# Will this change to a Trainium2 kernel pass its check?

The kernel runs 3 model parts in a row (fnetl, yuan, dsdec) on the 8 cores of one Trainium2 chip. It is written with Tile and Bass and kept as a source tree under src/, which a build step joins into one file. The check builds it, runs it in the instruction-level simulator with the race detector on, and compares the outputs with a reference. The source before the change passes.

## The change

~~~diff
--- a/src/dsdec/stage_ffn.py
+++ b/src/dsdec/stage_ffn.py
@@ -47,11 +47,12 @@
         dve.hold(nc.tensor, made)
         for part in range(2):
             out = a.bank(3 + part, KD // 2 * B).rearrange("p (m t) -> p m t", m=KD // 2)
-            for m in range(KD // 2):
-                for k in range(len(FT)):
-                    rows = FT[k][1]
-                    w = a["WDN"][:rows, k, cols(KD // 2 * part + m)]
-                    ins = nc.tensor.matmul(out[:, m, :], w, a["HID3"][:rows, k, :], start=k == 0, stop=k == len(FT) - 1)
+            last = len(FT) - 1
+            for m, k in [(m, k) for m in range(KD // 2) for k in range(last)] + [(m, last) for m in range(KD // 2)]:
+                w = a["WDN"][: FT[k][1], k, cols(KD // 2 * part + m)]
+                ins = nc.tensor.matmul(
+                    out[:, m, :], w, a["HID3"][: FT[k][1], k, :], start=k == 0, stop=k == last, skip_group_check=True
+                )
             line, engine = (act, nc.scalar) if part else (dve, nc.vector)
             copy = nc.scalar.copy if part else nc.vector.tensor_copy
             pe.hold(engine, pe.tick(ins))
--- a/src/yuan/attend.py
+++ b/src/yuan/attend.py
@@ -74,7 +74,7 @@
         return self.kit.pe.tick(ins)
 def run(kit, s):
     nc, a, pe, act, dve = kit.nc, kit.arena, kit.pe, kit.act, kit.dve
-    p, heads = Projection(kit), [Head(kit, 0), Head(kit, 1)]
+    p, heads = Projection(kit, s), [Head(kit, 0), Head(kit, 1)]
     p.raw(0)
     p.raw(1)
     p.turn(0)
--- a/src/yuan/project.py
+++ b/src/yuan/project.py
@@ -5,12 +5,13 @@
 ORDER = (("WK", 0), ("WQ", 0), ("WK", 1), ("WQ", 1))
 RAW, TURNED, VALUES = (0, 1), (2, 3), (2, 3, 4)
 class Projection:
-    def __init__(self, kit):
+    def __init__(self, kit, s):
         self.kit, a = kit, kit.arena
         self.z = a["GZ"][:].rearrange("p r (k t) -> p r k t", k=KZ)
         self.products, self.turns, self.turned, self.values_out = [], [], [], []
         by_block = a["GZC"][:].rearrange("p k (r t) -> p k r t", r=8)
         self.by_block = kit.dve.tick(kit.nc.vector.tensor_copy(by_block, self.z.rearrange("p r k t -> p k r t")))
+        s.ends(kit.dve, *a.get("GZ", "GZC"))
     def raw(self, j):
         kit, (name, head) = self.kit, ORDER[j]
         nc, a, pe, dve = kit.nc, kit.arena, kit.pe, kit.dve
--- a/src/yuan/stage_attention.py
+++ b/src/yuan/stage_attention.py
@@ -5,7 +5,7 @@
 def run(kit):
     nc, a, pe, act, dve = kit.nc, kit.arena, kit.pe, kit.act, kit.dve
     with kit.section("yuan_attention") as s:
-        kit.warm(s, 7, 5)
+        kit.warm(s, 7, 2)
         mixed = attend.run(kit, s)
         kit.stream.feed(until="WU", after=(pe, 2))
         act.hold(nc.tensor, mixed)
@@ -20,6 +20,6 @@
         s.last()
         s.ends(pe, *a.get("AB", "QK", "V", "P", "PTT", "MIX", "WO", "CB"))
         s.ends(act, *a.get("QK", "V", "P", "PTT", "MIX", "STAT"))
-        s.ends(dve, *a.get("GZ", "GZC", "AB", "COS2", "SIN2", "V", "P", "PTT", "STAT"))
+        s.ends(dve, *a.get("AB", "COS2", "SIN2", "V", "P", "PTT", "STAT"))
         s.ends_all(pe, act, dve)
 
~~~

## Review

The diff moves the dve end of GZ and GZC to just after a copy in the Projection constructor, reorders the WDN matmuls, and changes the third argument of kit.warm from 5 to 2. Which lines of src name GZ, GZC, self.z or by_block, and so read or place these tiles?

~~~text
$ grep -rnE 'GZC?\b|self\.z\b|by_block|def (ends|ends_all|warm|last|section|hold|tick|get|bank)\b' src
src/schedule.py:45:    send(gather(flat(a["ZN"]), a["GZ"][:]), to_root(a["Y0R"][:80, :], a["Y0G"][:], lambda r: a["Y0G"][:, r, :]))
src/common/section.py:13:    def ends(self, line, *tensors):
src/common/section.py:15:    def ends_all(self, *lines):
src/common/section.py:20:    def last(self):
src/common/kit.py:18:    def section(self, name):
src/common/kit.py:20:    def warm(self, s, bank, microseconds):
src/common/arena.py:28:    def get(self, *names):
src/common/arena.py:30:    def bank(self, i, cols, *, rows=128, at=0, dtype=mybir.dt.float32):
src/common/lines.py:6:    def tick(self, instruction):
src/common/lines.py:10:    def hold(self, engine, count=None):
src/common/stream.py:47:    def hold(self, engine, *keys):
src/common/plan.py:78:    "GZ": ("IN", 0, (128, 8, 320), bf),
src/common/plan.py:79:    "GZC": ("IN", 5120, (128, 8, 320), bf),
src/yuan/project.py:10:        self.z = a["GZ"][:].rearrange("p r (k t) -> p r k t", k=KZ)
src/yuan/project.py:12:        by_block = a["GZC"][:].rearrange("p k (r t) -> p k r t", r=8)
src/yuan/project.py:13:        self.by_block = kit.dve.tick(kit.nc.vector.tensor_copy(by_block, self.z.rearrange("p r k t -> p k r t")))
src/yuan/project.py:22:            ins = nc.tensor.matmul(out, w, self.z[:, :, k, :], start=k == 0, stop=k == KZ - 1)
src/yuan/project.py:46:            z = kit.arena["GZC"][:, k, first : first + count]
src/yuan/stage_attention.py:23:        s.ends(dve, *a.get("GZ", "GZC", "AB", "COS2", "SIN2", "V", "P", "PTT", "STAT"))
src/yuan/attend.py:84:    s.ends(pe, *a.get("GZ", "WK", "WQ"))
src/yuan/attend.py:95:    dve.hold(nc.tensor, p.by_block)
src/yuan/attend.py:99:    s.ends(pe, *a.get("GZC", "WV"))
~~~

The grep showed readers of GZ at src/yuan/project.py line 22 and of GZC at line 46, placements in src/common/plan.py lines 78-79, and pe ends in src/yuan/attend.py lines 84 and 99. Which other tensors in the plan share the IN region and overlap those bytes?

~~~text
$ cat -n src/common/plan.py | sed -n '1,80p'
1	from concourse import mybir
2	bf, f32 = mybir.dt.bfloat16, mybir.dt.float32
3	REGIONS = {
4	    "K": 7552,
5	    "A": 44032,
6	    "B": 32768,
7	    "C": 24576,
8	    "D": 16384,
9	    "F": 27648,
10	    "H": 12288,
11	    "OUT": 10240,
12	    "IN": 10240,
13	    "W1": 2560,
14	    "W2": 6144,
15	    "W6": 4864,
16	    "W7": 1280,
17	    "W8": 1280,
18	    "W9": 1664,
19	    "W11": 4096,
20	    "W12": 768,
21	    "W13": 2304,
22	}
23	PLACES = {
24	    "CB": ("K", 0, (128, 640), bf),
25	    "ONES_B": ("K", 1280, (128, 128), bf),
26	    "IDF": ("K", 1536, (128, 128), f32),
27	    "VECB": ("K", 2048, (128, 108), bf),
28	    "YGA": ("K", 2272, (128, 16), f32),
29	    "EPS": ("K", 2336, (128, 1), f32),
30	    "TURN3": ("K", 2368, (128, 2), bf),
31	    "COS2": ("K", 2400, (128, 320), bf),
32	    "SIN2": ("K", 3040, (128, 320), bf),
33	    "M3": ("K", 3680, (128, 128), bf),
34	    "STAT": ("K", 4064, (128, 64), f32),
35	    "LNR": ("K", 4320, (128, 160), f32),
36	    "GCR": ("K", 4960, (3, 512), bf),
37	    "QP": ("K", 5984, (128, 5, 3, 32), bf),
38	    "MASK": ("K", 7488, (128, 1), f32),
39	    "ZERO": ("K", 6976, (128, 256), bf),
40	    "X": ("A", 0, (128, 5, 1024), bf),
41	    "CD": ("A", 10240, (128, 8, 1024), bf),
42	    "SD": ("A", 26624, (128, 8, 1024), bf),
43	    "CT": ("C", 0, (128, 2, 640), bf),
44	    "X1R": ("C", 0, (128, 8, 80), f32),
45	    "CTT": ("C", 2560, (128, 5, 160), bf),
46	    "PT": ("C", 4160, (128, 8, 2, 80), bf),
47	    "XO": ("C", 6720, (128, 1024), bf),
48	    "TABF": ("C", 8768, (128, 512), f32),
49	    "VECR": ("C", 10816, (128, 128), bf),
50	    "CSN": ("C", 11584, (80, 2, 4, 64), bf),
51	    "Y0R": ("C", 13120, (128, 1024), bf),
52	    "H1": ("C", 15360, (128, 4, 640), bf),
53	    "WU1": ("D", 0, (128, 8, 512), bf),
54	    "WD1": ("D", 8192, (128, 4, 1024), bf),
55	    "FOLD": ("H", 0, (128, 4, 256), bf),
56	    "VS": ("W1", 0, (128, 8, 80), f32),
57	    "CV": ("W2", 0, (128, 8, 80), f32),
58	    "SQ": ("W2", 2560, (128, 8, 80), bf),
59	    "X1B0": ("W2", 3840, (128, 4, 80), bf),
60	    "X1B1": ("W2", 4480, (128, 4, 80), bf),
61	    "VB": ("W7", 0, (128, 8, 80), bf),
62	    "Y0T": ("W8", 0, (128, 8, 80), bf),
63	    "Y0G": ("F", 0, (80, 8, 1024), bf),
64	    "SUM0": ("H", 2048, (128, 8, 320), bf),
65	    "SUM1": ("H", 7168, (128, 8, 320), bf),
66	    "OUT0": ("OUT", 0, (128, 8, 320), bf),
67	    "OUT1": ("OUT", 5120, (128, 8, 320), bf),
68	    "IN0": ("IN", 0, (128, 8, 320), bf),
69	    "IN1": ("IN", 5120, (128, 8, 320), bf),
70	    "WG": ("A", 0, (128, 16, 688), bf),
71	    "WU": ("A", 22016, (128, 16, 688), bf),
72	    "WQ": ("B", 0, (128, 16, 256), bf),
73	    "WK": ("B", 8192, (128, 16, 256), bf),
74	    "WV": ("B", 16384, (128, 16, 256), bf),
75	    "WO": ("B", 24576, (128, 2, 2048), bf),
76	    "WDN": ("C", 0, (128, 6, 2048), bf),
77	    "ZN": ("W12", 0, (128, 8, 40), bf),
78	    "GZ": ("IN", 0, (128, 8, 320), bf),
79	    "GZC": ("IN", 5120, (128, 8, 320), bf),
80	    "PTT": ("D", 0, (128, 2, 3, 320), bf),
~~~

Lines 68-69 and 78-79 of src/common/plan.py put IN0 on the bytes of GZ and IN1 on the bytes of GZC, so a wait for the GZ and GZC readers matters there. What do ends, ends_all and last in src/common/section.py, found by the first grep, do with a line and its tensors?

~~~text
$ cat -n src/common/section.py | sed -n '1,60p'
1	class Section:
2	    def __init__(self, kit, name):
3	        self.kit, self.done = kit, {}
4	        self.guard = kit.tc.tile_critical(name=name, done=self.done)
5	    def __enter__(self):
6	        for line in self.kit.lines:
7	            line.n = 0
8	        self.kit.arena.touched.clear()
9	        self.kit.arena.used.clear()
10	        self.kit.stream.enter(self)
11	        self.guard.__enter__()
12	        return self
13	    def ends(self, line, *tensors):
14	        self.at(line.sem, line.n, tensors)
15	    def ends_all(self, *lines):
16	        for line in lines:
17	            self.ends(line, *(self.kit.arena.banks[i] for i in sorted(self.kit.arena.touched)))
18	    def at(self, sem, value, tensors):
19	        self.done.setdefault((sem, value), []).extend(t[:] for t in tensors)
20	    def last(self):
21	        for line in self.kit.lines:
22	            if line.n:
23	                line.chain()
24	                line.tick(line.engine.nop())
25	                self.at(line.sem, line.n, ())
26	    def __exit__(self, *exc):
27	        listed = {t.name for tensors in self.done.values() for t in tensors}
28	        missing = {name for name in self.kit.arena.used if self.kit.arena.placed[name].name not in listed}
29	        assert exc[0] or not missing, f"done= leaves out {sorted(missing)}: the section would drain"
30	        for line in self.kit.lines:
31	            assert exc[0] or not line.n or (line.sem, line.n) in self.done, "last() is missing"
32	        return self.guard.__exit__(*exc)
~~~

What order does the pe end at line 84 of src/yuan/attend.py, named by the first grep, have against the matmuls that read GZ, and against the moved dve end?

~~~text
$ cat -n src/yuan/attend.py | sed -n '18,97p'
18	    def score(self):
19	        kit, nc, a = self.kit, self.kit.nc, self.kit.arena
20	        k, q, ident = keys(kit, self.head), queries(kit, self.head), a["CB"]
21	        for i, (first, rows) in enumerate(TT):
22	            s = a.bank(SCORES[self.head][i], first + rows, rows=rows)
23	            nc.tensor.matmul(s, q[:, first : first + rows], k[:, : first + rows], start=True, stop=False)
24	            causal = ident[:rows, CAUSAL : CAUSAL + rows]
25	            ins = nc.tensor.matmul(s[:, first : first + rows], ident[:rows, :rows], causal, start=False, stop=True)
26	            self.scored.append(kit.pe.tick(ins))
27	    def maxima(self):
28	        kit, nc = self.kit, self.kit.nc
29	        for i, (first, rows) in enumerate(TT):
30	            kit.pe.hold(nc.vector, self.scored[i])
31	            s = kit.arena.bank(SCORES[self.head][i], first + rows, rows=rows)
32	            self.found.append(kit.dve.tick(nc.vector.tensor_reduce(self.low[:rows, i : i + 1], s, AX.X, ALU.max, negate=True)))
33	    def exponentials(self):
34	        kit, nc = self.kit, self.kit.nc
35	        for i, (first, rows) in enumerate(TT):
36	            kit.dve.hold(nc.scalar, self.found[i])
37	            s = kit.arena.bank(SCORES[self.head][i], first + rows, rows=rows)
38	            ins = nc.scalar.activation(
39	                self.weights(i), s, ACTF.Exp, bias=self.low[:rows, i : i + 1], accum_out=self.total[:rows, i : i + 1]
40	            )
41	            self.raised.append(kit.act.tick(ins))
42	    def normalise(self):
43	        kit, nc = self.kit, self.kit.nc
44	        for i, (_, rows) in enumerate(TT):
45	            kit.act.hold(nc.vector, self.raised[i])
46	            kit.dve.tick(nc.vector.reciprocal(self.rate[:rows, i : i + 1], self.total[:rows, i : i + 1]))
47	        for i, (_, rows) in enumerate(TT):
48	            kit.dve.hold(nc.vector, kit.dve.n - 2 + i if i == 0 else kit.dve.n)
49	            w = self.weights(i)
50	            self.scaled.append(kit.dve.tick(nc.vector.tensor_scalar_mul(w, w, self.rate[:rows, i : i + 1])))
51	    def turn(self):
52	        kit, nc, a = self.kit, self.kit.nc, self.kit.arena
53	        flat = a.bank(TURNED[self.head], 600, dtype=mybir.dt.bfloat16)
54	        for i, (first, rows) in enumerate(TT):
55	            kit.dve.hold(nc.tensor, self.scaled[i])
56	            for j in range(i + 1):
57	                at, cols = STARTS[j] + first - TT[j][0], TT[j][1]
58	                block = a["P"][:rows, self.head, i, TT[j][0] : TT[j][0] + cols]
59	                ins = nc.tensor.transpose(flat[:cols, at : at + rows], block, a["CB"][:rows, :rows])
60	        return kit.pe.tick(ins)
61	    def turned_leave(self, full, line, engine):
62	        kit, a = self.kit, self.kit.arena
63	        copy = kit.nc.scalar.copy if line is kit.act else kit.nc.vector.tensor_copy
64	        flat = a.bank(TURNED[self.head], 600, dtype=mybir.dt.bfloat16)
65	        kit.pe.hold(engine, full)
66	        for j, (first, rows) in enumerate(TT):
67	            ins = copy(a["PTT"][:rows, self.head, j, : T - first], flat[:rows, STARTS[j] : STARTS[j] + T - first])
68	        return line.tick(ins)
69	    def mix(self):
70	        a, out = self.kit.arena, self.kit.arena.bank(MIXED[self.head], T)
71	        for j, (first, rows) in enumerate(TT):
72	            v = a["V"][:rows, j, 128 * self.head : 128 * self.head + 128]
73	            ins = self.kit.nc.tensor.matmul(out[:, first:], v, a["PTT"][:rows, self.head, j, : T - first], start=j == 0, stop=j == 2)
74	        return self.kit.pe.tick(ins)
75	def run(kit, s):
76	    nc, a, pe, act, dve = kit.nc, kit.arena, kit.pe, kit.act, kit.dve
77	    p, heads = Projection(kit), [Head(kit, 0), Head(kit, 1)]
78	    p.raw(0)
79	    p.raw(1)
80	    p.turn(0)
81	    p.raw(2)
82	    p.turn(1)
83	    p.raw(3)
84	    s.ends(pe, *a.get("GZ", "WK", "WQ"))
85	    p.turn(2)
86	    act.hold(nc.tensor, p.turned[1])
87	    heads[0].score()
88	    heads[0].maxima()
89	    heads[0].exponentials()
90	    p.turn(3)
91	    act.hold(nc.tensor, p.turned[3])
92	    dve.hold(nc.tensor, p.products[3])
93	    heads[1].score()
94	    heads[1].maxima()
95	    dve.hold(nc.tensor, p.by_block)
96	    full = [p.values(0), p.values(1)]
97	    act.hold(nc.tensor, heads[0].raised[0])
~~~

Section.ends records the line's current count and ends_all adds touched banks; src/yuan/attend.py keeps the pe end of GZ at line 84, after raw(3), while the dve end, moved into the Projection constructor, would now carry a low count. What does tick in src/common/lines.py, found by the first grep, increment, and does chain or hold protect an intermediate count?

~~~text
$ cat -n src/common/lines.py | sed -n '1,50p'
1	class Line:
2	    def __init__(self, tc, engine, name):
3	        self.engine = engine
4	        self.sem = tc.alloc_semaphore(f"line_{name}")
5	        self.n = 0
6	    def tick(self, instruction):
7	        instruction.then_inc(self.sem, 1)
8	        self.n += 1
9	        return self.n
10	    def hold(self, engine, count=None):
11	        engine.wait_ge(self.sem, self.n if count is None else count)
12	    def chain(self):
13	        self.engine.wait_ge(self.sem, self.n)
~~~

In src/common/lines.py tick adds 1 and hold waits for at least a count, so an early dve end names whatever count follows the by_block copy. What does warm in src/common/kit.py, line 20 of the first grep, issue for its microseconds, and does it tick a line or touch a bank?

~~~text
$ cat -n src/common/kit.py | sed -n '1,50p'
1	from src.common.arena import Arena
2	from src.common.exchange import Exchange
3	from src.common.lines import Line
4	from src.common.section import Section
5	from src.common.stream import Stream
6	class Kit:
7	    def __init__(self, tc, ins, outs):
8	        self.tc, self.nc, self.ins, self.outs = tc, tc.nc, ins, outs
9	        nc = tc.nc
10	        self.pe = Line(tc, nc.tensor, "pe")
11	        self.act = Line(tc, nc.scalar, "act")
12	        self.dve = Line(tc, nc.vector, "dve")
13	        self.pool = Line(tc, nc.gpsimd, "pool")
14	        self.lines = (self.pe, self.act, self.dve, self.pool)
15	        self.arena = Arena(nc)
16	        self.stream = Stream(tc)
17	        self.exchange = Exchange(tc)
18	    def section(self, name):
19	        return Section(self, name)
20	    def warm(self, s, bank, microseconds):
21	        nc, zero = self.nc, self.arena["ZERO"]
22	        for _ in range(round(microseconds / 0.11)):
23	            ins = nc.tensor.matmul(self.arena.bank(bank, 256), zero[:, :128], zero[:], start=True, stop=True)
24	        self.pe.tick(ins)
25	        s.ends(self.pe, zero)
~~~

warm ends on one pe tick whatever its count, and touches bank 7 only by matmul with start and stop. The open hazards are the early dve end before IN0 or IN1 reuse, and the start bits of groups left open in one bank. Where does src use skip_group_check, IN0, IN1 or WDN?

~~~text
$ grep -rnE 'skip_group_check|"IN[01]"|f"IN|"WDN"|"HID3"|"GZC?"|allow_|\bKD\b.*=|"IN"' src
src/schedule.py:29:    halves = (gather(flat(kit.arena[f"{name}{part}"]), kit.arena[f"IN{part}"][:]) for part in range(2))
src/schedule.py:45:    send(gather(flat(a["ZN"]), a["GZ"][:]), to_root(a["Y0R"][:80, :], a["Y0G"][:], lambda r: a["Y0G"][:, r, :]))
src/schedule.py:48:    with kit.exchange.over(*a.get("SUM0", "SUM1", "IN0", "IN1", "RATE")):
src/schedule.py:55:    rows = [scatter(a[f"OUT{part}"][:], a[f"IN{part}"][:]) for part in range(2)]
src/schedule.py:78:    send(*(to_root(flat(a[f"FS{part}"]), a[f"IN{part}"][:], lambda r, part=part: a[f"IN{part}"][:, r, 0:192]) for part in range(2)))
src/common/plan.py:12:    "IN": 10240,
src/common/plan.py:68:    "IN0": ("IN", 0, (128, 8, 320), bf),
src/common/plan.py:69:    "IN1": ("IN", 5120, (128, 8, 320), bf),
src/common/plan.py:76:    "WDN": ("C", 0, (128, 6, 2048), bf),
src/common/plan.py:78:    "GZ": ("IN", 0, (128, 8, 320), bf),
src/common/plan.py:79:    "GZC": ("IN", 5120, (128, 8, 320), bf),
src/common/plan.py:131:    "HID3": ("W9", 1344, (128, 6, 24), bf),
src/fnetl/config.py:3:KD, KT = D // 128, T // 128
src/fnetl/stage_ffn.py:31:        got = a[f"IN{part}"][:].rearrange("p r (k t) -> p r k t", k=4)
src/fnetl/stage_ffn.py:86:        s.ends(pe, *a.get("IN0", "IN1", "WU1"))
src/fnetl/dft.py:27:                start=i == 0 and m % 3 == 0, stop=i == KT - 1, skip_group_check=True,
src/fnetl/dft.py:50:            value(m), a["XO"][:80, cols(m)], ident[:80, :80], start=m % 4 == 0, stop=False, skip_group_check=True
src/fnetl/dft.py:59:            last = k == KD - 1 and c == 1
src/fnetl/dft.py:62:                    value(m), a[place][:, k, cols(m)], pt[:, k, c, :], start=False, stop=last, skip_group_check=True
src/dsdec/config.py:3:KD = D // 128
src/dsdec/stage_out.py:21:        out = a.bank(1, KD * B).rearrange("p (m t) -> p m t", m=KD)
src/dsdec/stage_ffn.py:45:            made = dve.tick(nc.vector.tensor_tensor(a["HID3"][:rows, blocks, :], gated, up, MULT))
src/dsdec/stage_ffn.py:49:            out = a.bank(3 + part, KD // 2 * B).rearrange("p (m t) -> p m t", m=KD // 2)
src/dsdec/stage_ffn.py:53:                    w = a["WDN"][:rows, k, cols(KD // 2 * part + m)]
src/dsdec/stage_ffn.py:54:                    ins = nc.tensor.matmul(out[:, m, :], w, a["HID3"][:rows, k, :], start=k == 0, stop=k == len(FT) - 1)
src/dsdec/stage_ffn.py:61:        s.ends(pe, *a.get("X3T", "GO", "CB", "SQ3", "ONES_B", "WG3", "WU3", "HID3", "WDN"))
src/dsdec/stage_ffn.py:63:        s.ends(dve, *a.get("X4", "H3T", "LNR", "VECB", "SG3", "GT3", "HID3"))
src/dsdec/stage_finish.py:11:                ins = nc.tensor.matmul(total, a["CB"][:, :128], a[f"IN{part}"][:, r, 0:192], start=r == 0, stop=r == 7)
src/dsdec/stage_finish.py:22:        s.ends(pe, *a.get("IN0", "IN1", "CB", "Y2T"))
src/dsdec/loads.py:28:    wd, src = a["WDN"], ins["dsdec_w_down"]
src/yuan/config.py:3:KD = D // 128
src/yuan/project.py:10:        self.z = a["GZ"][:].rearrange("p r (k t) -> p r k t", k=KZ)
src/yuan/project.py:12:        by_block = a["GZC"][:].rearrange("p k (r t) -> p k r t", r=8)
src/yuan/project.py:46:            z = kit.arena["GZC"][:, k, first : first + count]
src/yuan/stage_ffn.py:11:        parts = [a[f"IN{part}"][:].rearrange("p r (k t) -> p r k t", k=KD // 2) for part in range(2)]
src/yuan/stage_ffn.py:49:        s.ends(pe, *a.get("IN0", "IN1", "WG", "WU"))
src/yuan/stage_ffn.py:57:                    nc.tensor.matmul(out, a["WDN"][:, k, cols(m)], a["HID"][:, k, :], start=k == 0, stop=False)
src/yuan/stage_ffn.py:61:                nc.tensor.matmul(out, a["WDN"][half, len(FT) - 1, cols(m)], a["HID"][half, len(FT) - 1, :], start=False, stop=False)
src/yuan/stage_ffn.py:73:        kit.stream.hold(nc.tensor, "WDN")
src/yuan/stage_ffn.py:74:        evacuate.by_receiver(kit, s, KD, (4, 5, 6, 7, 0, 1, 2, 3), product, per_part=8, tokens=ROWS, after_part=last_rows)
(49 lines in all)
~~~

The grep listed src/fnetl/dft.py lines 27, 50 and 62 as the other skip_group_check users: line 27 starts where i == 0 and m % 3 == 0, line 50 where m % 4 == 0, and line 62 has start=False, whereas the diff sets start for each m at k == 0. In src/fnetl/dft.py, do several groups share one bank while open, and how many starts does that bank get?

~~~text
$ cat -n src/fnetl/dft.py | sed -n '10,68p'
10	    hold(nc.tensor, "CT0", "CT1")
11	    turned = a.bank(0, 800, dtype=mybir.dt.bfloat16)
12	    for i in range(KT):
13	        for c in range(2):
14	            at = 80 * (2 * i + c)
15	            ins = nc.tensor.transpose(turned[:, at : at + 80], a["CT"][:80, c, 128 * i : 128 * i + 128], ident[:80, :80])
16	    pe.hold(nc.vector, pe.tick(ins))
17	    ct_ready = dve.tick(nc.vector.tensor_copy(ctt[:].rearrange("p i t -> p (i t)"), turned))
18	    dve.hold(nc.tensor, ct_ready)
19	    full = {}
20	    for i in range(KT):
21	        if i % 2 == 0:
22	            hold(nc.tensor, f"X{i}")
23	        for m in range(KD):
24	            bank, at = BANK_OF[m]
25	            ins = nc.tensor.matmul(
26	                a.bank(bank, 160, at=at), a["X"][:, i, cols(m)], ctt[:, i, :],
27	                start=i == 0 and m % 3 == 0, stop=i == KT - 1, skip_group_check=True,
28	            )
29	            if i == KT - 1 and (m % 3 == 2 or m == KD - 1):
30	                full[bank] = pe.tick(ins)
31	    ready = {}
32	    for bank, count in full.items():
33	        line, engine = (act, nc.scalar) if bank % 2 else (dve, nc.vector)
34	        first, blocks = 3 * (bank - 1), min(3, KD - 3 * (bank - 1))
35	        both = a.bank(bank, 160 * blocks).rearrange("p (m c t) -> p m c t", m=blocks, c=2)
36	        pe.hold(engine, count)
37	        if line is act:
38	            nc.scalar.copy(pt[:, first : first + blocks, 0, :], both[:, :, 0, :])
39	            ins = nc.scalar.mul(pt[:, first : first + blocks, 1, :], both[:, :, 1, :], -1.0)
40	        else:
41	            nc.vector.tensor_copy(pt[:, first : first + blocks, 0, :], both[:, :, 0, :])
42	            ins = nc.vector.tensor_scalar_mul(pt[:, first : first + blocks, 1, :], both[:, :, 1, :], -1.0)
43	        ready[bank] = (line, line.tick(ins))
44	    meanwhile()
45	    def value(m):
46	        return a.bank(V_BANKS[m // 4], ROWS, at=ROWS * (m % 4))
47	    hold(nc.tensor, "XO")
48	    for m in range(KD):
49	        nc.tensor.matmul(
50	            value(m), a["XO"][:80, cols(m)], ident[:80, :80], start=m % 4 == 0, stop=False, skip_group_check=True
51	        )
52	    for k in range(KD):
53	        if k % 3 == 0:
54	            line, count = ready[BANK_OF[k][0]]
55	            line.hold(nc.tensor, count)
56	        for c, place in enumerate(("CD", "SD")):
57	            if k % 2 == 0:
58	                hold(nc.tensor, f"{place}{k}")
59	            last = k == KD - 1 and c == 1
60	            for m in range(KD):
61	                ins = nc.tensor.matmul(
62	                    value(m), a[place][:, k, cols(m)], pt[:, k, c, :], start=False, stop=last, skip_group_check=True
63	                )
64	                if last and m % 4 == 3:
65	                    pe.tick(ins)
66	    return pe.n - 1, pe.n
~~~

src/fnetl/dft.py keeps several m groups open in one bank and gives each bank one start, the first block with i == 0 at lines 23-28 and m % 4 == 0 at line 50. Which pages or library lines state what a matmul start bit marks in a PSUM bank, beyond its own output columns?

~~~text
$ grep -rnE 'zero.?region|pending.?zero|skip_group_check|start=True|start_tensor|accumulat.* (bank|2 ?KB|region)|start flag|start bit' docs
(library or docs, not printed)
~~~

The grep pointed to docs/trainium-docs/memories/02-psum.md lines 13-14, 126, 156 and 173: a start=True matmul clears the has_written bits of its whole bank on the quadrants it writes, so a group still open there loses its partial sum at its following start=False matmul, and with the group check skipped no error message reports it. In src/dsdec/stage_ffn.py, do all m of a part share one bank, and does anything rescue their partial sums?

~~~text
$ cat -n src/dsdec/stage_ffn.py | sed -n '1,66p'
1	from concourse import mybir
2	from src.common import norm
3	from src.common.layout import cols
4	from src.dsdec import small_norm
5	from src.dsdec.config import B, FT, KD
6	ACTF, MULT = mybir.ActivationFunctionType, mybir.AluOpType.mult
7	def run(kit):
8	    nc, a, pe, act, dve = kit.nc, kit.arena, kit.pe, kit.act, kit.dve
9	    with kit.section("dsdec_ffn") as s:
10	        ident, total = a["CB"][:, :128], a.bank(0, KD * B)
11	        nc.tensor.matmul(total, ident, a["X3T"][:], start=True, stop=False)
12	        kit.warm(s, 4, 3)
13	        for r in range(8):
14	            ins = nc.tensor.matmul(total, ident, a["GO"][:, r, :], start=False, stop=r == 7)
15	        x4 = total.rearrange("p (m t) -> p m t", m=KD)
16	        pe.hold(nc.vector, pe.tick(ins))
17	        scaled = small_norm.scaled(kit, s, x4, "dsdec_g_m")
18	        dve.hold(nc.scalar, scaled)
19	        dve.hold(nc.tensor, scaled)
20	        gates, ups = ([a.bank(bank, 3 * B).rearrange("p (m t) -> p m t", m=3) for bank in banks] for banks in ((1, 6), (2, 7)))
21	        tail, full = FT[5][1], []
22	        for m, (first, count) in enumerate(FT):
23	            at = 64 if count == tail else 0
24	            outs = (gates[m // 3][:count, m % 3, :], "WG3"), (ups[m // 3][at : at + count, m % 3, :], "WU3")
25	            for k in range(KD):
26	                for out, name in outs:
27	                    ins = nc.tensor.matmul(out, a[name][:, k, first : first + count], a["H3T"][:, k, :], start=k == 0, stop=k == KD - 1)
28	            if m == 0:
29	                known, rate = small_norm.rate(kit, x4, a.bank(5, B))
30	                nc.scalar.preload_act_table(ACTF.Silu)
31	                act.hold(nc.vector, known)
32	                dve.tick(nc.vector.tensor_copy(a["X4"][:], x4))
33	            if m % 3 == 2:
34	                full.append(pe.tick(ins))
35	        dve.chain()
36	        for half, rows, at, m in ((0, 128, 0, slice(0, 3)), (1, 128, 0, slice(0, 2)), (1, tail, 64, slice(2, 3))):
37	            pe.hold(nc.vector, full[half])
38	            blocks, count = slice(m.start + 3 * half, m.stop + 3 * half), m.stop - m.start
39	            gate, up, gated = a["GT3"][:rows, 0, blocks, :], a["GT3"][:rows, 1, blocks, :], a["SG3"][:rows, blocks, :]
40	            over = norm.over(rate[:rows], count)
41	            dve.hold(nc.scalar, dve.tick(nc.vector.tensor_tensor(gate, gates[half][:rows, m, :], over, MULT)))
42	            dve.tick(nc.vector.tensor_tensor(up, ups[half][at : at + rows, m, :], over, MULT))
43	            act.hold(nc.vector, act.tick(nc.scalar.activation(gated, gate, ACTF.Silu)))
44	            dve.chain()
45	            made = dve.tick(nc.vector.tensor_tensor(a["HID3"][:rows, blocks, :], gated, up, MULT))
46	        s.ends(pe, a["H3T"])
47	        dve.hold(nc.tensor, made)
48	        for part in range(2):
49	            out = a.bank(3 + part, KD // 2 * B).rearrange("p (m t) -> p m t", m=KD // 2)
50	            for m in range(KD // 2):
51	                for k in range(len(FT)):
52	                    rows = FT[k][1]
53	                    w = a["WDN"][:rows, k, cols(KD // 2 * part + m)]
54	                    ins = nc.tensor.matmul(out[:, m, :], w, a["HID3"][:rows, k, :], start=k == 0, stop=k == len(FT) - 1)
55	            line, engine = (act, nc.scalar) if part else (dve, nc.vector)
56	            copy = nc.scalar.copy if part else nc.vector.tensor_copy
57	            pe.hold(engine, pe.tick(ins))
58	            line.tick(copy(a[f"FS{part}"][:], out))
59	            s.ends(line, a[f"FS{part}"])
60	        s.last()
61	        s.ends(pe, *a.get("X3T", "GO", "CB", "SQ3", "ONES_B", "WG3", "WU3", "HID3", "WDN"))
62	        s.ends(act, *a.get("SQ3", "LNR", "EPS", "SG3", "GT3"))
63	        s.ends(dve, *a.get("X4", "H3T", "LNR", "VECB", "SG3", "GT3", "HID3"))
64	        s.ends_all(pe, act, dve)
~~~

src/dsdec/stage_ffn.py line 49 takes one bank per part for all m, FT has index 5 at line 21, and nothing rescues the sums before the copy at line 58. The early GZ and GZC end is still open. How does lib treat several done entries naming one tensor at tile_critical?

~~~text
$ grep -rnE 'tile_critical|\bdone\b' lib/concourse
(library or docs, not printed)
~~~

The grep pointed to lib/concourse/tile_rust.pyi lines 849-854, where tile_critical takes the done dictionary, without showing how several entries combine. What does the text from line 849 on say about a tensor listed under two semaphores?

~~~text
$ cat -n lib/concourse/tile_rust.pyi | sed -n '849,925p'
(library or docs, not printed)
~~~

The signature at lib/concourse/tile_rust.pyi lines 849-855 did not show how two done entries for one tensor combine, so that question stays open. The start bits are settled: src/dsdec/stage_ffn.py puts all m of a part in one bank. What does the check report for the changed kernel?

## Verdict

1. Old src/dsdec/stage_ffn.py lines 50-54 finished all k of one m before the next m started. The change runs k below last for each m, then k == last for each m, and keeps start at k == 0 for each m.
2. Line 49 gives each part one bank for all m. docs/trainium-docs/memories/02-psum.md lines 14, 126 and 156 say that a start clears the accumulate bits of the whole bank on the written quadrants. The start of m + 1 therefore clears the bits of m, and the late k == last matmul of m overwrites its partial sum. Within each part, the last m alone keeps its whole sum.
3. src/fnetl/dft.py lines 27 and 50 keep groups open together with one start per bank. skip_group_check=True exempts the WDN matmuls from the group check; line 173 of that page says that, with the check skipped, a start that clears the bits of another group gives wrong numbers, which a comparison with a reference finds and no error message reports. The copy at line 58 takes the damaged sums into FS.
4. GZ and GZC share bytes with IN0 and IN1 (src/common/plan.py lines 68-69, 78-79). The early dve end follows the by_block tick, the dve's one access in the printed lines; the pe ends at src/yuan/attend.py lines 84 and 99 remain. How Tile joins both entries was not seen, so this hazard is open but likely harmless.
5. The shorter warm still ticks once (src/common/kit.py lines 22-25), so counts stay.
6. The overwritten sums weigh most: wrong values.

Forecast: wrong values.

## The check

~~~text
tile_stack_fnetl_yuan_dsdec.py: 41 modules, 1834 lines
Relative error of output 0 in the simulator: 2.731e-03
Relative error of output 1 in the simulator: 6.372e-03
Relative error of output 2 in the simulator: 3.557e-01
E   AssertionError: relative error 3.556535e-01 > 2e-2 in output 2
E   assert 0.35565349717095684 < 0.02
1 failed
~~~

## Finding the cause

The check reported output 2 at relative error 3.557e-01 and outputs 0 and 1 under 2e-2, which fits a fault in one network's numbers. Which output does src write from the FS tiles or dsdec stages, and what do the changed matmul lines now hold?

~~~text
$ grep -rnE 'outs\[|outs\.|outs =|HID3|k == last|last = len\(FT\)|"FS[01]"|f"FS|Y2T|OUTPUTS' src
src/schedule.py:52:    store(kit, kit.outs[0][:, :], a["Y0G"][:])
src/schedule.py:71:        store(kit, kit.outs[1][:, :1024], a["Y1G0"][:])
src/schedule.py:76:    store(kit, kit.outs[1][:, 1024:], a["Y1G1"][:])
src/schedule.py:78:    send(*(to_root(flat(a[f"FS{part}"]), a[f"IN{part}"][:], lambda r, part=part: a[f"IN{part}"][:, r, 0:192]) for part in range(2)))
src/schedule.py:82:        nc.sync.dma_start(kit.outs[2][:, cols], a[f"Y2R{part}"][:24, :])
src/common/evacuate.py:6:        pair, outs = (first, first + 1), []
src/common/evacuate.py:11:            outs.append(a.bank(banks[m % len(banks)], 8 * tokens))
src/common/kit.py:8:        self.tc, self.nc, self.ins, self.outs = tc, tc.nc, ins, outs
src/common/plan.py:126:    "Y2T": ("W8", 0, (128, 16, 24), bf),
src/common/plan.py:129:    "FS0": ("W9", 576, (128, 8, 24), bf),
src/common/plan.py:130:    "FS1": ("W9", 960, (128, 8, 24), bf),
src/common/plan.py:131:    "HID3": ("W9", 1344, (128, 6, 24), bf),
src/dsdec/stage_ffn.py:24:            outs = (gates[m // 3][:count, m % 3, :], "WG3"), (ups[m // 3][at : at + count, m % 3, :], "WU3")
src/dsdec/stage_ffn.py:45:            made = dve.tick(nc.vector.tensor_tensor(a["HID3"][:rows, blocks, :], gated, up, MULT))
src/dsdec/stage_ffn.py:50:            last = len(FT) - 1
src/dsdec/stage_ffn.py:54:                    out[:, m, :], w, a["HID3"][: FT[k][1], k, :], start=k == 0, stop=k == last, skip_group_check=True
src/dsdec/stage_ffn.py:59:            line.tick(copy(a[f"FS{part}"][:], out))
src/dsdec/stage_ffn.py:60:            s.ends(line, a[f"FS{part}"])
src/dsdec/stage_ffn.py:62:        s.ends(pe, *a.get("X3T", "GO", "CB", "SQ3", "ONES_B", "WG3", "WU3", "HID3", "WDN"))
src/dsdec/stage_ffn.py:64:        s.ends(dve, *a.get("X4", "H3T", "LNR", "VECB", "SG3", "GT3", "HID3"))
src/dsdec/stage_finish.py:13:            n = dve.tick(nc.vector.tensor_tensor(a["Y2T"][:, m, :], total.rearrange("p (m t) -> p m t", m=KD // 2), a["X4"][:, m, :], ADD))
src/dsdec/stage_finish.py:17:                ins = nc.tensor.transpose(rows[:, 128 * j : 128 * j + 128], a["Y2T"][:, 8 * part + j, :], a["CB"][:, :128])
src/dsdec/stage_finish.py:22:        s.ends(pe, *a.get("IN0", "IN1", "CB", "Y2T"))
src/dsdec/stage_finish.py:23:        s.ends(dve, *a.get("X4", "Y2T"))
~~~

src/schedule.py line 82 writes outs[2], and lines 78 and src/dsdec/stage_finish.py line 13 lead from FS0 and FS1 through IN0 and IN1 to it; line 54 of src/dsdec/stage_ffn.py holds start=k == 0. Does one start per bank bring output 2 under the limit?

The assertion names output 2 at relative error 3.557e-01. src/dsdec/stage_ffn.py line 54 sets start=k == 0 for every m, while line 49 places the 8 m groups of a part (FS tiles are 128, 8, 24 at src/common/plan.py lines 129-130) in one bank. The changed loop leaves each group open until k == last. The start of the next m clears the accumulate bits of the whole bank, so the k == last matmul of each earlier m overwrites the partial sum over the earlier k. The skipped group check reports nothing. The copy at line 59 takes these values into FS0 and FS1; src/schedule.py line 78 sends them to IN0 and IN1, and src/dsdec/stage_finish.py line 11 adds the ranks' parts for output 2.

~~~diff
--- a/src/dsdec/stage_ffn.py
+++ b/src/dsdec/stage_ffn.py
@@ -51,7 +51,7 @@
             for m, k in [(m, k) for m in range(KD // 2) for k in range(last)] + [(m, last) for m in range(KD // 2)]:
                 w = a["WDN"][: FT[k][1], k, cols(KD // 2 * part + m)]
                 ins = nc.tensor.matmul(
-                    out[:, m, :], w, a["HID3"][: FT[k][1], k, :], start=k == 0, stop=k == last, skip_group_check=True
+                    out[:, m, :], w, a["HID3"][: FT[k][1], k, :], start=m == k == 0, stop=k == last, skip_group_check=True
                 )
             line, engine = (act, nc.scalar) if part else (dve, nc.vector)
             copy = nc.scalar.copy if part else nc.vector.tensor_copy
~~~

The check likely passes: the one start at m 0 and k 0 clears the bank's bits, the first matmul of each other m finds clear bits and overwrites, and later k add, so output 2 likely falls below 2e-2 while outputs 0 and 1 stay as they were.

~~~text
tile_stack_fnetl_yuan_dsdec.py: 41 modules, 1834 lines
Relative error of output 0 in the simulator: 2.731e-03
Relative error of output 1 in the simulator: 6.372e-03
Relative error of output 2 in the simulator: 7.368e-03
1 passed
~~~

## Why

In src/dsdec/stage_ffn.py the eight m groups of a part share one PSUM bank; the change delayed each group's last k until all eight had started, with a start for every m. By docs/trainium-docs/memories/02-psum.md, start=True clears the has_written bits of the whole bank on the quadrants written, and a start=False matmul replaces elements whose bit is clear. So each m but the last lost its earlier sum. Output 2 had relative error 3.557e-01; with start=m == k == 0 as the sole edit it came to 7.368e-03 and the check passed, the early dve end and shorter warm still in place. A start for each m failed while earlier groups in the bank awaited their last k; finishing each group before the next start held, as did interleaved groups under one start, on their first matmul.

Read before the verdict: src/common/plan.py:1-80, src/common/section.py:1-60, src/yuan/attend.py:18-97, src/common/lines.py:1-50, src/common/kit.py:1-50, src/fnetl/dft.py:10-68, src/dsdec/stage_ffn.py:1-66, lib/concourse/tile_rust.pyi:849-925.
